# Will this change to a Trainium2 kernel pass its check?

The kernel runs 3 model parts in a row (granite350, mixerl, yuan) on the 8 cores of one Trainium2 chip. It is written with Tile and Bass and kept as a source tree under src/, which a build step joins into one file. The check builds it, runs it in the instruction-level simulator with the race detector on, and compares the outputs with a reference. The source before the change passes.

## The change

~~~diff
--- a/src/order.py
+++ b/src/order.py
@@ -1,37 +1,37 @@
 ORDER = [
-    ("consts",), ("squares", 0), ("scales", 0), ("prepare",), ("turn", 0, 0), ("squares", 1), ("turn", 1, 1), ("project", 0), ("rotate", 0),
-    ("scales", 1), ("squares", 2), ("split", 0), ("squares", 3), ("project", 1), ("rotate", 1), ("turn", 2, 0), ("split", 1), ("others",),
-    ("scales", 2), ("peak", 0, 0), ("row", 0), ("turn", 3, 1), ("peak", 1, 0), ("project", 2), ("rotate", 2), ("row", 1), ("scales", 3),
-    ("score", 0, 0), ("value", 0, 0), ("norm", 0), ("split", 2), ("squares", 4), ("project", 3), ("rotate", 3), ("scales", 4), ("mix", 0),
-    ("peak", 2, 0), ("turn", 4, 0), ("score", 1, 0), ("value", 1, 0), ("send", 0), ("squares", 5), ("norm", 1), ("peak", 2, 1), ("mix", 1),
-    ("split", 3), ("send", 1), ("scales", 5), ("row", 2), ("project", 4), ("rotate", 4), ("score", 2, 0), ("score", 2, 1), ("value", 2, 0),
-    ("value", 2, 1), ("turn", 5, 1), ("norm", 2), ("peak", 3, 0), ("mix", 2), ("split", 4), ("resid", 0), ("peak", 3, 1), ("project", 5),
-    ("rotate", 5), ("row", 3), ("clear", 0), ("send", 2), ("rturn", 0), ("resid", 1), ("turn", 6, 0), ("peak", 4, 0), ("score", 3, 0),
-    ("score", 3, 1), ("value", 3, 0), ("value", 3, 1), ("squares", 6), ("peak", 4, 1), ("split", 5), ("rturn", 1), ("peak", 4, 2), ("resid", 2),
-    ("peak", 4, 3), ("squares", 7), ("scales", 6), ("norm", 3), ("project", 6), ("rotate", 6), ("rturn", 2), ("row", 4), ("mix", 3), ("gscale", 0),
-    ("gate", 0), ("hid", 0), ("peak", 5, 0), ("score", 4, 0), ("score", 4, 1), ("value", 4, 0), ("score", 4, 2), ("value", 4, 1), ("value", 4, 2),
-    ("send", 3), ("hturn", 0), ("scales", 7), ("peak", 5, 1), ("norm", 4), ("turn", 7, 1), ("down", 0), ("dsend", 0), ("peak", 5, 2), ("split", 6),
-    ("mix", 4), ("gscale", 1), ("gate", 1), ("hid", 1), ("peak", 5, 3), ("project", 7), ("rotate", 7), ("hturn", 1), ("row", 5), ("gscale", 2),
-    ("gate", 2), ("hid", 2), ("peak", 6, 0), ("split", 7), ("down", 1), ("dsend", 1), ("peak", 6, 1), ("send", 4), ("hturn", 2), ("peak", 6, 2),
-    ("clear", 1), ("diag", 0), ("fold", 0, 0, 1), ("fold", 0, 1, 0), ("down", 2), ("dsend", 2), ("peak", 6, 3), ("score", 5, 0),
-    ("score", 5, 1), ("value", 5, 0), ("score", 5, 2), ("value", 5, 1), ("value", 5, 2), ("norm", 5), ("clear", 2), ("clear", 3), ("add", 0),
-    ("mstat", 0), ("diag", 1), ("fold", 1, 0, 1), ("fold", 1, 1, 0), ("row", 6), ("resid", 3), ("peak", 7, 0), ("rturn", 3), ("add", 1),
-    ("mstat", 1), ("peak", 7, 1), ("resid", 4), ("mix", 5), ("peak", 7, 2), ("add", 2), ("mstat", 2), ("peak", 7, 3),
-    ("diag", 2), ("fold", 2, 0, 1), ("fold", 2, 1, 0), ("rturn", 4), ("row", 7), ("mvec",), ("gscale", 3), ("gate", 3), ("hid", 3), ("send", 5),
-    ("score", 6, 0), ("score", 6, 1), ("value", 6, 0), ("score", 6, 2), ("value", 6, 1), ("score", 6, 3), ("value", 6, 2), ("value", 6, 3),
-    ("mcenter", 0), ("mscale", 0), ("mcenter", 1), ("mscale", 1), ("mcenter", 2), ("mscale", 2), ("norm", 6), ("diag", 3), ("fold", 3, 0, 1),
-    ("fold", 3, 1, 0), ("hturn", 3), ("mup", 0), ("mup", 1), ("mup", 2), ("down", 3), ("dsend", 3), ("mix", 6), ("mdn",), ("mout",),
-    ("resid", 5), ("gscale", 4), ("gate", 4), ("hid", 4), ("send", 6), ("diag", 4), ("fold", 4, 0, 1), ("fold", 4, 1, 0), ("rturn", 5),
+    ("consts",), ("turn", 0, 0), ("squares", 0), ("scales", 0), ("clear", 0), ("clear", 1), ("clear", 2), ("prepare",), ("turn", 1, 1),
+    ("project", 0), ("clear", 3), ("squares", 1), ("turn", 2, 0), ("scales", 1), ("squares", 2), ("rotate", 0), ("project", 1), ("scales", 2),
+    ("rotate", 1), ("squares", 3), ("project", 2), ("split", 0), ("scales", 3), ("rotate", 2), ("split", 1), ("peak", 0, 0), ("split", 2),
+    ("turn", 3, 1), ("row", 0), ("peak", 1, 0), ("row", 1), ("peak", 2, 0), ("score", 0, 0), ("peak", 2, 1), ("value", 0, 0), ("score", 1, 0),
+    ("norm", 0), ("row", 2), ("others",), ("diag", 0), ("mix", 0), ("value", 1, 0), ("score", 2, 0), ("norm", 1), ("send", 0), ("project", 3),
+    ("score", 2, 1), ("value", 2, 0), ("rotate", 3), ("mix", 1), ("value", 2, 1), ("send", 1), ("squares", 4), ("norm", 2), ("mix", 2),
+    ("turn", 4, 0), ("send", 2), ("squares", 5), ("scales", 4), ("turn", 5, 1), ("scales", 5), ("resid", 0), ("project", 4), ("rturn", 0),
+    ("resid", 1), ("project", 5), ("rturn", 1), ("resid", 2), ("rturn", 2), ("rotate", 4), ("split", 3), ("mvec",), ("gate", 0), ("squares", 6),
+    ("gscale", 0), ("rotate", 5), ("squares", 7), ("gscale", 1), ("hid", 0), ("gate", 1), ("scales", 6), ("gscale", 2), ("hid", 1), ("hturn", 0),
+    ("gate", 2), ("scales", 7), ("hid", 2), ("down", 0), ("hturn", 1), ("mprep",), ("down", 1), ("dsend", 0), ("hturn", 2), ("turn", 6, 0),
+    ("down", 2), ("dsend", 1), ("dsend", 2), ("split", 4), ("project", 6), ("split", 5), ("rotate", 6), ("add", 0), ("fold", 0, 0, 1), ("peak", 3, 0),
+    ("turn", 7, 1), ("add", 1), ("add", 2), ("fold", 0, 1, 0), ("diag", 1), ("split", 6), ("project", 7), ("fold", 1, 0, 1), ("home", 0),
+    ("rotate", 7), ("peak", 3, 1), ("fold", 1, 1, 0), ("diag", 2), ("row", 3), ("split", 7), ("mstat", 0), ("mstat", 1), ("mstat", 2), ("peak", 4, 0),
+    ("score", 3, 0), ("peak", 4, 1), ("fold", 2, 0, 1), ("peak", 4, 2), ("value", 3, 0), ("score", 3, 1), ("peak", 4, 3), ("value", 3, 1),
+    ("mcenter", 0), ("row", 4), ("mcenter", 1), ("score", 4, 0), ("mscale", 0), ("mcenter", 2), ("score", 4, 1), ("mup", 0), ("mscale", 1),
+    ("mup", 1), ("mscale", 2), ("mup", 2), ("norm", 3), ("value", 4, 0), ("mdn",), ("mix", 3), ("value", 4, 1), ("score", 4, 2), ("send", 3),
+    ("value", 4, 2), ("mout",), ("peak", 5, 0), ("fold", 2, 1, 0), ("diag", 3), ("fold", 3, 0, 1), ("norm", 4), ("mbias",), ("peak", 5, 1),
+    ("fold", 3, 1, 0), ("diag", 4), ("mix", 4), ("send", 4), ("fold", 4, 0, 1), ("peak", 5, 2), ("fold", 4, 1, 0), ("diag", 5), ("mcup", 0),
+    ("mdev",), ("mcup", 1), ("mrow",), ("mcup", 2), ("mcor", 0), ("mcup", 3), ("mcor", 1), ("peak", 5, 3), ("mcor", 2), ("mcor", 3), ("mcdn", 0),
+    ("mcdn", 1), ("mcdn", 2), ("fold", 5, 0, 1), ("madd", 0), ("mhand", 0), ("fold", 5, 1, 0), ("diag", 6), ("madd", 1), ("mhand", 1),
+    ("fold", 6, 0, 1), ("madd", 2), ("fold", 6, 1, 0), ("diag", 7), ("row", 5), ("fold", 7, 0, 1), ("peak", 6, 0), ("fold", 7, 1, 0), ("score", 5, 0),
+    ("score", 5, 1), ("value", 5, 0), ("score", 5, 2), ("value", 5, 1), ("peak", 6, 1), ("value", 5, 2), ("peak", 6, 2), ("norm", 5), ("peak", 6, 3),
+    ("mix", 5), ("send", 5), ("row", 6), ("peak", 7, 0), ("score", 6, 0), ("peak", 7, 1), ("score", 6, 1), ("value", 6, 0), ("peak", 7, 2),
+    ("score", 6, 2), ("value", 6, 1), ("score", 6, 3), ("peak", 7, 3), ("value", 6, 2), ("value", 6, 3), ("norm", 6), ("row", 7), ("mix", 6),
     ("score", 7, 0), ("score", 7, 1), ("value", 7, 0), ("score", 7, 2), ("value", 7, 1), ("score", 7, 3), ("value", 7, 2), ("value", 7, 3),
-    ("hturn", 4), ("diag", 5), ("fold", 5, 0, 1), ("fold", 5, 1, 0), ("norm", 7), ("down", 4), ("dsend", 4), ("add", 3), ("mix", 7),
-    ("gscale", 5), ("gate", 5), ("hid", 5), ("resid", 6), ("diag", 6), ("fold", 6, 0, 1), ("fold", 6, 1, 0), ("rturn", 6), ("hturn", 5),
-    ("diag", 7), ("fold", 7, 0, 1), ("fold", 7, 1, 0), ("send", 7), ("add", 4), ("mprep",), ("mdev",), ("mcup", 0), ("mcup", 1), ("mrow",),
-    ("mcor", 0), ("mcup", 2), ("mcor", 1), ("mcup", 3), ("mcor", 2), ("mcor", 3), ("mcdn", 0), ("mcdn", 1), ("resid", 7), ("mcdn", 2), ("mbias",),
-    ("madd", 0), ("rturn", 7), ("gscale", 6), ("gate", 6), ("hid", 6), ("madd", 1), ("mhand", 0), ("mhand", 1), ("home", 0), ("down", 5),
-    ("dsend", 5), ("hturn", 6), ("madd", 2), ("down", 6), ("dsend", 6), ("gscale", 7), ("gate", 7), ("hid", 7), ("hturn", 7), ("down", 7),
-    ("dsend", 7), ("home", 1), ("yscale",), ("ygate", 0), ("yrow",), ("yact", 0), ("ygate", 1), ("yact", 1), ("yhid", 0), ("ygate", 2), ("yact", 2),
+    ("norm", 7), ("mix", 7), ("yscale",), ("ygate", 0), ("yrow",), ("ygate", 1), ("yact", 0), ("yact", 1), ("yhid", 0), ("ygate", 2), ("yact", 2),
     ("yhid", 1), ("ygate", 3), ("yact", 3), ("yhid", 2), ("ygate", 4), ("yact", 4), ("yhid", 3), ("ygate", 5), ("yact", 5), ("yhid", 4), ("yhid", 5),
-    ("ydn", 0, 0), ("add", 5), ("ydn", 0, 1), ("add", 6), ("ydn", 1, 0), ("add", 7), ("home", 2), ("show", 0), ("show", 1), ("show", 2),
-    ("yadd", 0, 0), ("yadd", 0, 1), ("ydn", 1, 1), ("yadd", 1, 0), ("show", 3), ("yadd", 1, 1), ("show", 4),
+    ("ydn", 0, 0), ("ydn", 0, 1), ("ydn", 1, 0), ("yadd", 0, 0), ("ydn", 1, 1), ("yadd", 0, 1), ("resid", 3), ("yadd", 1, 0), ("rturn", 3),
+    ("resid", 4), ("resid", 5), ("yadd", 1, 1), ("rturn", 4), ("send", 6), ("rturn", 5), ("gscale", 3), ("gate", 3), ("hid", 3), ("send", 7),
+    ("hturn", 3), ("gscale", 4), ("gate", 4), ("gscale", 5), ("hid", 4), ("down", 3), ("hturn", 4), ("gate", 5), ("dsend", 3), ("hid", 5),
+    ("down", 4), ("hturn", 5), ("resid", 6), ("down", 5), ("dsend", 4), ("resid", 7), ("add", 3), ("rturn", 6), ("dsend", 5), ("rturn", 7),
+    ("add", 4), ("home", 1), ("gscale", 6), ("gate", 6), ("gscale", 7), ("hid", 6), ("add", 5), ("gate", 7), ("hid", 7), ("hturn", 6), ("down", 6),
+    ("hturn", 7), ("dsend", 6), ("down", 7), ("dsend", 7), ("add", 6), ("add", 7), ("home", 2), ("show", 0), ("show", 1), ("show", 2), ("show", 3),
+    ("show", 4),
 ]
 
~~~

## Review

The change puts the named steps of the list ORDER in src/order.py into another sequence. Which files make up src/, so that the reader of ORDER can be found?

~~~text
$ wc -l src/*
    1 src/NAME
  206 src/build.py
   69 src/common/arena.py
    7 src/common/banks.py
   16 src/common/columns.py
   29 src/common/consts.py
   13 src/common/exchange.py
   22 src/common/home.py
    7 src/common/isa.py
   20 src/common/kit.py
   44 src/common/parts.py
   19 src/common/pe.py
   20 src/common/rms.py
   11 src/common/stream.py
   14 src/common/swiglu.py
  105 src/granite350/attend.py
    7 src/granite350/config.py
   63 src/granite350/ffn.py
   12 src/granite350/finish.py
   72 src/granite350/front.py
   48 src/granite350/output.py
   41 src/granite350/plan.py
   27 src/granite350/prepare.py
   16 src/granite350/scales.py
   21 src/main.py
  103 src/mixerl/channels.py
    2 src/mixerl/config.py
   28 src/mixerl/finish.py
   32 src/mixerl/norm.py
   14 src/mixerl/plan.py
   14 src/mixerl/prepare.py
   63 src/mixerl/tokens.py
   36 src/order.py
   32 src/outputs.py
   28 src/schedule.py
    5 src/yuan/config.py
   31 src/yuan/down.py
   44 src/yuan/fold.py
   64 src/yuan/gate.py
   17 src/yuan/plan.py
 1423 total
~~~

The listing shows src/schedule.py with 28 lines and src/common/arena.py with 69 lines among the files of src/. How does src/schedule.py consume the ORDER list, and does it check or permute the steps?

~~~text
$ cat -n src/schedule.py | sed -n '1,28p'
1	from src import order, outputs
2	from src.common import consts, stream
3	from src.granite350 import attend, ffn, finish as granite_finish, front, output, plan as granite_plan, prepare, scales
4	from src.mixerl import channels, finish as mixer_finish, norm, plan as mixer_plan, prepare as mixer_prepare, tokens
5	from src.yuan import down, fold, gate, plan as yuan_plan
6	STEPS = {
7	    "consts": consts.emit, "clear": consts.clear, "home": outputs.send, "show": outputs.show,
8	    "prepare": prepare.fold, "others": prepare.others, "squares": scales.squares, "scales": scales.scales,
9	    "turn": front.turn, "project": front.project, "rotate": front.rotate, "split": front.split,
10	    "peak": attend.peak, "row": attend.row, "score": attend.score, "value": attend.value, "norm": attend.norm, "mix": attend.mix,
11	    "send": output.send_mix, "resid": output.residual, "rturn": output.turn,
12	    "gscale": ffn.scales, "gate": ffn.gate, "hid": ffn.hidden, "hturn": ffn.turn, "down": ffn.down, "dsend": ffn.send_parts, "add": granite_finish.add,
13	    "mvec": mixer_prepare.spread, "mstat": norm.stats, "mcenter": norm.center, "mscale": norm.scale, "mup": tokens.up, "mdn": tokens.down,
14	    "mout": tokens.hand_out, "mprep": channels.prepare, "mdev": channels.deviations, "mrow": channels.rows, "mcup": channels.up, "mcor": channels.correct,
15	    "mbias": channels.add_bias, "mcdn": channels.down,
16	    "madd": mixer_finish.add, "mhand": mixer_finish.hand_over,
17	    "diag": fold.diagonals, "fold": fold.fold, "yscale": gate.scales, "yrow": gate.rows, "ygate": gate.gate, "yact": gate.activate, "yhid": gate.hidden,
18	    "ydn": down.down, "yadd": down.add,
19	}
20	def run(k):
21	    for load in granite_plan.loads(k):
22	        stream.issue(k, load)
23	    stream.trickle(k, mixer_plan.loads(k) + yuan_plan.loads(k), 500)
24	    left = {"free": tuple((b, (k.pe, 0)) for b in range(8))}
25	    left["junk"], left["rotation"] = (k.act, 0), (k.dve, 0)
26	    at = (0, 0, 0, 0)
27	    for what, *args in order.ORDER:
28	        at = STEPS[what](k, *args, at, left)
~~~

The listing shows src/common/arena.py with 69 lines, a likely home of the memory placement. How does the arena place tiles, and does placement depend on the order of the steps?

~~~text
$ cat -n src/common/arena.py | sed -n '1,69p'
1	from types import SimpleNamespace
2	from src.common.isa import BANK, BF, F32, P
3	CONSTS = {
4	    "ident": ((128,), BF), "mask": ((128,), BF), "mask_t": ((2, 128), BF), "ones": ((128,), F32), "neg": ((128,), F32),
5	    "half": ((8,), F32), "onesb": ((128,), BF), "negb": ((128,), BF), "rows": ((128,), BF), "cols": ((45,), F32), "colb": ((16,), BF),
6	}
7	GRANITE_W = {"g_wo": ((8, 128), BF), "g_wgu": ((8, 512), BF), "g_wd": ((2, 1024), BF)}
8	MIXER_W = {"m_wtu": ((3, 512), BF), "m_wtd": ((4, 384), BF), "m_wup": ((8, 512), BF), "m_wdn": ((4, 1024), BF), "m_row": ((3, 128), BF), "m_vec": ((3, 128), BF)}
9	YUAN_W = {"y_w": ((8, 1376), BF), "y_wd": ((6, 2048), BF), "y_stage": ((3, 1376), BF), "y_fold": ((2, 344), F32), "y_dg": ((2, 128), BF)}
10	KEPT = {
11	    "m_bs": ((3, 6), F32), "m_bg": ((3, 8, 6), F32), "g_yall0": ((3, 1024), BF), "g_yall1": ((2, 1024), BF), "g_yall2": ((3, 1024), BF), "m_yall": ((3, 1024), BF),
12	    "g_y": ((8, 128), BF), "m_y": ((3, 128), BF), "g_part": ((3, 1024), BF), "g_parts": ((3, 8, 128), BF),
13	}
14	GRANITE_FRONT = {
15	    "g_x": ((8, 1024), BF), "g_wqkv": ((8, 256), BF), "g_gain": ((8,), BF), "g_ga": ((8,), F32), "g_cs": ((8, 2, 32), BF), "g_rstd": ((8,), F32), "g_xt": ((3, 8, 128), BF), "g_ss": ((8,), F32), "g_csr": ((3, 2, 32), F32), "g_t1": ((3, 2, 32), F32), "g_t2": ((3, 2, 32), F32),
16	    "g_qk": ((3, 192), BF), "g_q": ((8, 2, 128), BF), "g_k": ((1024,), BF), "g_v": ((8, 66), BF), "g_nmx": ((2, 2), F32),
17	    "g_nm": ((2,), BF), "g_p": ((8, 2, 128), BF), "g_rs": ((2,), F32), "g_mixn": ((128,), BF),
18	}
19	GRANITE_FFN = {
20	    "g_xs": ((8, 128), BF), "g_mix": ((8, 128), BF), "g_mixg": ((3, 8, 128), BF), "g_x1n": ((8, 128), F32), "g_x1b": ((2, 128), BF),
21	    "g_junk1": ((8, 128), BF), "g_x1": ((8, 65), F32), "g_x1g": ((3, 8, 65), F32), "g_hr": ((8,), F32), "g_cc": ((8,), F32),
22	    "g_th": ((256,), F32), "g_tmp": ((256,), F32), "g_hid": ((2, 256), BF), "g_hidt": ((2, 128), BF),
23	}
24	JUNK = {"y_w": YUAN_W["y_w"], "g_junk": ((1024,), BF)}
25	MIXER = {
26	    "m_h2g": ((8, 210), F32), "m_h": ((3, 128), F32), "m_hb": ((3, 128), BF), "m_u": ((4, 128), BF), "m_mv": ((3, 2), F32), "m_rs": ((3,), F32), "m_sh": ((3,), F32),
27	    "m_x2": ((3, 128), F32), "m_xb": ((3, 128), BF), "m_h2t": ((210,), F32), "m_hid": ((4, 384), BF), "m_srow": ((512,), BF), "m_bcol": ((4,), F32),
28	    "m_rh": ((2, 3), BF), "m_nm": ((3,), BF), "m_nrow": ((384,), BF), "m_rows": ((384,), F32), "m_junk": ((2, 128), BF), "y_t": ((130,), F32), "y_g": ((8, 130), F32),
29	    "m_parts": ((3, 8, 128), BF),
30	}
31	MIXER_PART = {"m_part": ((3, 1024), BF)}
32	MIXER_PRE = {"m_h2g": MIXER["m_h2g"], "m_pre": ((2, 384), F32)}
33	YUAN = {
34	    "y_hr": ((2,), F32), "y_r": ((2,), F32), "y_rh": ((2, 2), BF), "y_rows": ((256,), F32), "y_gh": ((3, 256), F32), "y_th": ((3, 256), F32),
35	    "y_hid": ((6, 256), BF),
36	}
37	YUAN_PARTS = {"y_part": ((4, 1024), BF), "y_parts": ((4, 8, 128), BF)}
38	YUAN_OUT = {"y_yall0": ((2, 8, 128), BF), "y_yall1": ((2, 8, 128), BF), "y_y": ((2, 2, 128), BF)}
39	LAYOUT = [
40	    ("consts", CONSTS, None), ("granite_w", GRANITE_W, None), ("mixer_w", MIXER_W, None), ("yuan_w", YUAN_W, None), ("kept", KEPT, None),
41	    ("junk", JUNK, "yuan_w"), ("front", GRANITE_FRONT, None), ("ffn", GRANITE_FFN, None), ("mixer", MIXER, "front"), ("mixer_part", MIXER_PART, "front"), ("mixer_pre", MIXER_PRE, "front"), ("yuan", {**MIXER, **YUAN}, "front"), ("yuan_out", YUAN_OUT, "front"),
42	    ("yuan_parts", YUAN_PARTS, "mixer_w"),
43	]
44	SIZE = {BF: 2, F32: 4}
45	def bytes_of(shape, dtype):
46	    n = SIZE[dtype]
47	    for d in shape:
48	        n *= d
49	    return (n + 31) // 32 * 32
50	def offsets():
51	    base, end, out = {}, 0, {}
52	    for region, tensors, on in LAYOUT:
53	        at = base[region] = end if on is None else base[on]
54	        for name, (shape, dtype) in tensors.items():
55	            out[name] = at
56	            at += bytes_of(shape, dtype)
57	        end = max(end, at)
58	    return out, end
59	def slab_of(nc):
60	    return nc.sbuf_tensor("slab", [P, offsets()[1] // 4], F32)
61	def open_slab(nc):
62	    table, size = offsets()
63	    start = nc.sbuf_base - size
64	    assert start % 32 == 0
65	    return SimpleNamespace(
66	        **{name: nc.alloc_sbuf_tensor_at(name, [P, *shape], dtype, offset=start + table[name])
67	           for name, (shape, dtype) in {name: x for _, tensors, _ in LAYOUT for name, x in tensors.items()}.items()})
68	def open_banks(nc):
69	    return [nc.alloc_psum_tensor(f"bank{i}", [P, BANK], F32) for i in range(8)]
~~~

src/schedule.py runs ORDER from the top, with line 28 threading at and the dictionary left; it shows no check. Arena lines 39-43 overlay mixer, mixer_part, mixer_pre, yuan and yuan_out on front, junk on yuan_w, yuan_parts on mixer_w. The hazards are overlays used too early and engine order. What does channels.prepare touch, now that mprep precedes project 6?

~~~text
$ cat -n src/mixerl/channels.py | sed -n '1,80p'
1	from src.common import banks, columns, exchange, parts, pe as group, rms
2	from src.common.isa import A, BF, F, P
3	from src.mixerl.config import EPS, TILES
4	def prepare(k, at, left):
5	    nc, m = k.nc, k.t
6	    pe, act, dve, pool = at
7	    nc.tensor.wait_ge(k.load["w_up"], 128)
8	    nc.tensor.wait_ge(*left["columns"])
9	    pair = [banks.take(k, left) for _ in range(2)]
10	    row, col = (k.banks[b] for b in pair)
11	    group.product(nc, row[0:1, :], [(m.colb[:, r : r + 1], m.m_wup[:, r]) for r in range(8)]).then_inc(k.pe, 1)
12	    for j in range(4):
13	        for r in range(8):
14	            mm = nc.tensor.matmul(col[:, j : j + 1], lhsT=m.m_wup[:, r, j * P : j * P + P], rhs=m.colb[:, 8 + r : 9 + r], start=j + r == 0, stop=j + r == 10)
15	    mm.then_inc(k.pe, 1)
16	    nc.scalar.wait_ge(k.pe, pe + 1)
17	    nc.scalar.copy(m.m_srow[0:1, :], row[0:1, :]).then_inc(k.act, 1)
18	    nc.vector.wait_ge(k.pe, pe + 2)
19	    nc.vector.tensor_tensor(out=m.m_bcol[:], in0=col[:, 0:4], in1=columns.cols(k, "b_up", 4), op=A.add).then_inc(k.dve, 1)
20	    left["s row"], left["bias columns"] = (k.act, act + 1), (k.dve, dve + 1)
21	    banks.give(left, pair[0], left["s row"])
22	    banks.give(left, pair[1], left["bias columns"])
23	    return pe + 2, act + 1, dve + 1, pool
24	def up(k, j, at, left):
25	    nc, m = k.nc, k.t
26	    bank = left["m_hid in", j] = banks.take(k, left)
27	    b = k.banks[bank][:, 0 : TILES * P]
28	    nc.tensor.wait_ge(k.h2_in, exchange.PIECE)
29	    for r in range(8):
30	        nc.tensor.matmul(b, lhsT=m.m_wup[:, r, j * P : j * P + P], rhs=m.m_h2g[:, r, 0:192].bitcast(BF), start=r == 0, stop=False)
31	    return at
32	def deviations(k, at, left):
33	    nc, m = k.nc, k.t
34	    pe, act, dve, pool = at
35	    nc.vector.wait_ge(k.h2_in, exchange.PIECE)
36	    for i in range(TILES):
37	        nc.vector.bn_aggr(out=m.m_mv[:, i], in_=m.m_h2g[:, :, 192 + 6 * i : 198 + 6 * i]).then_inc(k.dve, 1)
38	    nc.gpsimd.wait_ge(k.dve, dve + 3)
39	    rms.inverse_root(k, at, m.m_mv[:, :, 1], m.m_rs[:], EPS)
40	    nc.vector.wait_ge(k.dve, dve + 3)
41	    nc.vector.tensor_tensor(out=m.m_nm[:], in0=m.m_sh[:], in1=m.m_mv[:, :, 0], op=A.subtract).then_inc(k.dve, 1)
42	    nc.vector.wait_ge(k.pool, pool + 2)
43	    nc.vector.tensor_copy(m.m_rh[:, 0], m.m_rs[:]).then_inc(k.dve, 1)
44	    nc.vector.wait_ge(k.dve, dve + 5)
45	    nc.vector.tensor_tensor(out=m.m_rh[:, 1], in0=m.m_rs[:], in1=m.m_rh[:, 0], op=A.subtract).then_inc(k.dve, 1)
46	    left["m deviations"] = (k.dve, dve + 6)
47	    return pe, act, dve + 6, pool + 2
48	def rows(k, at, left):
49	    nc, m = k.nc, k.t
50	    pe, act, dve, pool = at
51	    pair = [banks.take(k, left) for _ in range(2)]
52	    b = [k.banks[x] for x in pair]
53	    nc.tensor.wait_ge(*left["m deviations"])
54	    for i in range(TILES):
55	        nc.tensor.matmul(b[0][0:1, i * P : i * P + P], lhsT=m.m_nm[:, i : i + 1], rhs=m.ident[:], start=i == 0, stop=i == TILES - 1)
56	    mm = group.spread(nc, b[1], [[m.m_rh[:, q, i : i + 1] for q in range(2)] for i in range(TILES)], m.ident)
57	    mm.then_inc(k.pe, 1)
58	    nc.scalar.wait_ge(k.pe, pe + 1)
59	    nc.scalar.copy(m.m_nrow[0:1, :], b[0][0:1, 0 : TILES * P]).then_inc(k.act, 1)
60	    nc.scalar.copy(m.m_rows[:], b[1][:, 0 : TILES * P]).then_inc(k.act, 1)
61	    left["n row"], left["r rows"] = (k.act, act + 1), (k.act, act + 2)
62	    banks.give(left, pair[0], left["n row"])
63	    banks.give(left, pair[1], left["r rows"])
64	    return pe + 1, act + 2, dve, pool
65	def correct(k, j, at, left):
66	    nc, m = k.nc, k.t
67	    pe, act, dve, pool = at
68	    bank = left["m_hid in", j]
69	    b, pre = k.banks[bank][:, 0 : TILES * P], m.m_pre[:, j % 2]
70	    nc.tensor.wait_ge(*left["s row"])
71	    nc.tensor.wait_ge(*left["n row"])
72	    nc.tensor.matmul(b, lhsT=m.m_srow[0:1, j * P : j * P + P], rhs=m.m_nrow[0:1, :], start=False, stop=True).then_inc(k.pe, 1)
73	    nc.vector.wait_ge(*left["r rows"])
74	    if j > 1:
75	        nc.vector.wait_ge(*left["hid", j - 2])
76	    nc.vector.wait_ge(k.pe, pe + 1)
77	    nc.vector.tensor_tensor(out=pre, in0=b, in1=m.m_rows[:], op=A.mult).then_inc(k.dve, 1)
78	    nc.scalar.wait_ge(*left["bias columns"])
79	    nc.scalar.wait_ge(k.dve, dve + 1)
80	    nc.scalar.activation(out=m.m_hid[:, j], in_=pre, func=F.Gelu_apprx_tanh, bias=m.m_bcol[:, j : j + 1]).then_inc(k.act, 1)
~~~

The arena places the mixer region at the base of front, so g_x and g_wqkv share bytes with mixer tensors. Which of the front tensors do turn, project, rotate and split read and write?

~~~text
$ cat -n src/granite350/front.py | sed -n '1,72p'
1	from src.common import banks, pe as group
2	from src.common.isa import A, BF, F, P
3	SLOTS = 3
4	def turn(k, t, on_act, at, left):
5	    nc, m, s = k.nc, k.t, t % SLOTS
6	    pe, act, dve, pool = at
7	    bank = left["front", t] = banks.take(k, left)
8	    b, to = k.banks[bank][:].bitcast(BF), m.g_xt[:, s].rearrange("p c n -> p (c n)")
9	    nc.tensor.wait_ge(*left["ident"])
10	    nc.tensor.wait_ge(k.load[f"x{t}"], 16)
11	    group.turn(nc, b, [m.g_x[:, t, c::8] for c in range(8)], m.ident).then_inc(k.pe, 1)
12	    if not on_act:
13	        nc.vector.wait_ge(k.pe, pe + 1)
14	        nc.vector.tensor_copy(to, b).then_inc(k.dve, 1)
15	        left["x turned", t] = (k.dve, dve + 1)
16	        return pe + 1, act, dve + 1, pool
17	    nc.scalar.wait_ge(k.pe, pe + 1)
18	    nc.scalar.copy(to, b).then_inc(k.act, 1)
19	    left["x turned", t] = (k.act, act + 1)
20	    return pe + 1, act + 1, dve, pool
21	def project(k, t, at, left):
22	    nc, m, s = k.nc, k.t, t % SLOTS
23	    pe, act, dve, pool = at
24	    qkv = k.banks[left["front", t]][:, 0:256]
25	    rstd = m.g_rstd[:, t : t + 1]
26	    nc.tensor.wait_ge(*left["x turned", t])
27	    for folded in left["w_qkv"]:
28	        nc.tensor.wait_ge(*folded)
29	    group.product(nc, qkv, [(m.g_xt[:, s, c], m.g_wqkv[:, c]) for c in range(8)]).then_inc(k.pe, 1)
30	    nc.gpsimd.wait_ge(*left["rstd", t])
31	    if t >= SLOTS:
32	        nc.gpsimd.wait_ge(*left["bank read", t - SLOTS])
33	    nc.gpsimd.wait_ge(k.load["cs0" if t < 3 else "cs1"], 32)
34	    nc.gpsimd.tensor_scalar(out=m.g_csr[:, s], in0=m.g_cs[:, t], scalar1=rstd, scalar2=None, op0=A.mult).then_inc(k.pool, 1)
35	    left["projected", t], left["scaled tables", t] = (k.pe, pe + 1), (k.pool, pool + 1)
36	    return pe + 1, act, dve, pool + 1
37	def rotate(k, t, at, left):
38	    nc, m, s = k.nc, k.t, t % SLOTS
39	    pe, act, dve, pool = at
40	    qkv = k.banks[left["front", t]][:, 0:256]
41	    nc.vector.wait_ge(*left["scaled tables", t])
42	    nc.vector.wait_ge(*left["projected", t])
43	    z = qkv[:, 0:192].rearrange("p (h s n) -> p h s n", h=3, s=2)
44	    cos = m.g_csr[:, s, 0:1].unsqueeze(1).broadcast_to([P, 3, 2, 32])
45	    nc.vector.wait_ge(*left["rotation"])
46	    nc.vector.tensor_tensor(out=m.g_t1[:], in0=z, in1=cos, op=A.mult).then_inc(k.dve, 1)
47	    sin = m.g_csr[:, s, 1:2].broadcast_to([P, 3, 32])
48	    for half in range(2):
49	        nc.vector.scalar_tensor_tensor(out=m.g_t2[:, :, half], in0=z[:, :, 1 - half], scalar=2.0 * half - 1.0, in1=sin, op0=A.mult, op1=A.mult).then_inc(k.dve, 1)
50	    nc.vector.wait_ge(k.dve, dve + 3)
51	    nc.vector.tensor_tensor(out=m.g_qk[:, s].rearrange("p (h s n) -> p h s n", h=3, s=2), in0=m.g_t1[:], in1=m.g_t2[:], op=A.add).then_inc(k.dve, 1)
52	    left["bank read", t] = (k.dve, dve + 3)
53	    left["rotated", t] = left["rotation"] = (k.dve, dve + 4)
54	    return pe, act, dve + 4, pool
55	def split(k, t, at, left):
56	    nc, m, s = k.nc, k.t, t % SLOTS
57	    pe, act, dve, pool = at
58	    b = k.banks[left["front", t]]
59	    bank = b[:].bitcast(BF)
60	    nc.scalar.wait_ge(*left["rstd", t])
61	    nc.scalar.wait_ge(*left["bank read", t])
62	    nc.scalar.activation(out=m.g_v[:, t, 0:64], in_=b[:, 192:256], func=F.Copy, scale=m.g_rstd[:, t : t + 1]).then_inc(k.act, 1)
63	    nc.tensor.wait_ge(*left["rotated", t])
64	    nc.tensor.wait_ge(k.act, act + 1)
65	    group.turn(nc, bank, [m.g_qk[:, s, h * 64 : h * 64 + 64] for h in range(3)], m.ident).then_inc(k.pe, 1)
66	    nc.scalar.wait_ge(k.pe, pe + 1)
67	    nc.scalar.copy(m.g_q[0:64, t].rearrange("p h n -> p (h n)"), bank[0:64, 0:256]).then_inc(k.act, 1)
68	    nc.scalar.copy(m.g_k[0:64, t * P : t * P + P], bank[0:64, 256:384]).then_inc(k.act, 1)
69	    left["v", t] = (k.act, act + 1)
70	    left["qk", t] = (k.act, act + 3)
71	    banks.give(left, left["front", t], left["qk", t])
72	    return pe + 1, act + 3, dve, pool
~~~

channels.prepare (lines 17 and 19) writes m_srow and m_bcol; project (line 29) reads g_wqkv. Arena lines 15, 25-27, 41 and 49 put the starts of g_wqkv and m_srow at byte 16384 of front, and mprep now precedes project 6 and 7: a main hazard. Who else writes g_wqkv, and what do prepare.fold and others set?

~~~text
$ cat -n src/granite350/prepare.py | sed -n '1,27p'
1	from src.common import banks, columns
2	from src.common.isa import A, F
3	def fold(k, at, left):
4	    nc, m = k.nc, k.t
5	    pe, act, dve, pool = at
6	    nc.vector.wait_ge(k.load["g_a"], 16)
7	    nc.vector.tensor_copy(m.g_ga[:], m.g_gain[:]).then_inc(k.dve, 1)
8	    for engine in (nc.vector, nc.scalar):
9	        engine.wait_ge(k.load["w_qkv"], 48)
10	        engine.wait_ge(k.dve, dve + 1)
11	    for c in range(8):
12	        w, gain = m.g_wqkv[:, c], m.g_ga[:, c : c + 1]
13	        if c % 2 == 0 or c == 7:
14	            nc.vector.tensor_scalar(out=w, in0=w, scalar1=gain, scalar2=None, op0=A.mult).then_inc(k.dve, 1)
15	        else:
16	            nc.scalar.activation(out=w, in_=w, func=F.Copy, scale=gain).then_inc(k.act, 1)
17	    left["w_qkv"] = (k.dve, dve + 6), (k.act, act + 3)
18	    return pe, act + 3, dve + 6, pool
19	def others(k, at, left):
20	    nc = k.nc
21	    nc.tensor.wait_ge(*left["ident"])
22	    nc.tensor.wait_ge(k.load["rows"], 128)
23	    bank = banks.take(k, left)
24	    at = columns.turn(k, k.banks[bank], at)
25	    left["columns"] = (k.dve, at[2])
26	    banks.give(left, bank, left["columns"])
27	    return at
~~~

front.project line 29 reads g_wqkv and channels lines 17, 19, 72 and 80 touch m_srow and m_bcol. Which lines in the whole of src/ name g_wqkv, w_qkv, m_srow, m_bcol, m_sh or m_mv?

~~~text
$ grep -rnE 'g_wqkv|w_qkv|m_srow|m_bcol|m_sh\b|m_mv|g_junk|\"columns\"|open_slab|slab_of' src
src/main.py:10:    with arena.slab_of(nc):
src/common/kit.py:5:    k = SimpleNamespace(tc=tc, nc=nc, ins=ins, t=arena.open_slab(nc), banks=arena.open_banks(nc), sends=0, credits=0)
src/common/arena.py:15:    "g_x": ((8, 1024), BF), "g_wqkv": ((8, 256), BF), "g_gain": ((8,), BF), "g_ga": ((8,), F32), "g_cs": ((8, 2, 32), BF), "g_rstd": ((8,), F32), "g_xt": ((3, 8, 128), BF), "g_ss": ((8,), F32), "g_csr": ((3, 2, 32), F32), "g_t1": ((3, 2, 32), F32), "g_t2": ((3, 2, 32), F32),
src/common/arena.py:21:    "g_junk1": ((8, 128), BF), "g_x1": ((8, 65), F32), "g_x1g": ((3, 8, 65), F32), "g_hr": ((8,), F32), "g_cc": ((8,), F32),
src/common/arena.py:24:JUNK = {"y_w": YUAN_W["y_w"], "g_junk": ((1024,), BF)}
src/common/arena.py:26:    "m_h2g": ((8, 210), F32), "m_h": ((3, 128), F32), "m_hb": ((3, 128), BF), "m_u": ((4, 128), BF), "m_mv": ((3, 2), F32), "m_rs": ((3,), F32), "m_sh": ((3,), F32),
src/common/arena.py:27:    "m_x2": ((3, 128), F32), "m_xb": ((3, 128), BF), "m_h2t": ((210,), F32), "m_hid": ((4, 384), BF), "m_srow": ((512,), BF), "m_bcol": ((4,), F32),
src/common/arena.py:59:def slab_of(nc):
src/common/arena.py:61:def open_slab(nc):
src/granite350/output.py:26:    nc.scalar.activation(out=m.g_junk1[:, t], in_=m.g_x1n[:, t], func=F.Square, scale=2.0**-4, accum_out=stat).then_inc(k.act, 1)
src/granite350/output.py:37:    nc.scalar.wait_ge(*left["columns"])
src/granite350/front.py:27:    for folded in left["w_qkv"]:
src/granite350/front.py:29:    group.product(nc, qkv, [(m.g_xt[:, s, c], m.g_wqkv[:, c]) for c in range(8)]).then_inc(k.pe, 1)
src/granite350/plan.py:10:SETS = {"w_qkv": 3, "g_a": 1, "cs0": 2, "cs1": 2, "xs": 1, "rows": 8, "w_o": 1, "w_gu": 2, "w_d": 1, **{f"x{t}": 1 for t in range(8)}}
src/granite350/plan.py:27:        yield "w_qkv", None, m.g_wqkv[:, :, a:b], g[n].rearrange("(p c) n -> p c n", p=P)
src/granite350/prepare.py:9:        engine.wait_ge(k.load["w_qkv"], 48)
src/granite350/prepare.py:12:        w, gain = m.g_wqkv[:, c], m.g_ga[:, c : c + 1]
src/granite350/prepare.py:17:    left["w_qkv"] = (k.dve, dve + 6), (k.act, act + 3)
src/granite350/prepare.py:25:    left["columns"] = (k.dve, at[2])
src/granite350/prepare.py:26:    banks.give(left, bank, left["columns"])
src/granite350/scales.py:9:    nc.scalar.activation(out=m.g_junk[:], in_=m.g_x[:, t], func=F.Square, scale=2.0**-5, accum_out=m.g_ss[:, t : t + 1]).then_inc(k.act, 1)
src/mixerl/tokens.py:39:        nc.vector.tensor_scalar(out=m.m_xb[:, i], in0=m.m_x2[:, i], scalar1=m.m_sh[:, i : i + 1], scalar2=None, op0=A.subtract).then_inc(k.dve, 1)
src/mixerl/tokens.py:50:    nc.scalar.wait_ge(*left["columns"])
src/mixerl/norm.py:15:    mean, var = m.m_mv[:, i, 0:1], m.m_mv[:, i, 1:2]
src/mixerl/norm.py:17:    nc.vector.bn_aggr(out=m.m_mv[:, i], in_=m.m_bg[:, i]).then_inc(k.dve, 1)
src/mixerl/norm.py:23:    nc.vector.tensor_tensor(out=m.m_sh[:, i : i + 1], in0=mean, in1=columns.col(k, "b_td", i), op=A.add).then_inc(k.dve, 1)
src/mixerl/channels.py:8:    nc.tensor.wait_ge(*left["columns"])
src/mixerl/channels.py:17:    nc.scalar.copy(m.m_srow[0:1, :], row[0:1, :]).then_inc(k.act, 1)
src/mixerl/channels.py:19:    nc.vector.tensor_tensor(out=m.m_bcol[:], in0=col[:, 0:4], in1=columns.cols(k, "b_up", 4), op=A.add).then_inc(k.dve, 1)
src/mixerl/channels.py:37:        nc.vector.bn_aggr(out=m.m_mv[:, i], in_=m.m_h2g[:, :, 192 + 6 * i : 198 + 6 * i]).then_inc(k.dve, 1)
src/mixerl/channels.py:39:    rms.inverse_root(k, at, m.m_mv[:, :, 1], m.m_rs[:], EPS)
src/mixerl/channels.py:41:    nc.vector.tensor_tensor(out=m.m_nm[:], in0=m.m_sh[:], in1=m.m_mv[:, :, 0], op=A.subtract).then_inc(k.dve, 1)
src/mixerl/channels.py:72:    nc.tensor.matmul(b, lhsT=m.m_srow[0:1, j * P : j * P + P], rhs=m.m_nrow[0:1, :], start=False, stop=True).then_inc(k.pe, 1)
src/mixerl/channels.py:80:    nc.scalar.activation(out=m.m_hid[:, j], in_=pre, func=F.Gelu_apprx_tanh, bias=m.m_bcol[:, j : j + 1]).then_inc(k.act, 1)
src/yuan/fold.py:8:    nc.gpsimd.wait_ge(*left["columns"])
src/yuan/fold.py:19:        engine.wait_ge(*left["diagonals", c] if on_pe else left["columns"])
~~~

In src/ the grep shows g_wqkv written by the load at granite plan line 27 and by prepare.fold lines 11-16; channels 17 and 19 write m_srow and m_bcol later. The arena's overlays share bytes under different names. Which lines of lib/concourse describe the reports on uninitialised, stale or foreign reads?

~~~text
$ grep -rnE 'another tensor|stale read|uninitiali[sz]ed|unwritten|overwritten by|now belongs|clobber' lib/concourse
(library or docs, not printed)
~~~

The grep pointed to bass_interp_rust.pyi lines 453-465, where a simulator option covers reads of unwritten or foreign bytes. What exactly does that stub say the option does, and is it on by default?

~~~text
$ cat -n lib/concourse/bass_interp_rust.pyi | sed -n '440,475p'
(library or docs, not printed)
~~~

The stub says that by default a read that meets unwritten bytes, or bytes of another tensor, raises; the option is off where a run does not test its data. channels.prepare waits for the load w_up and for columns. Does the mixer plan issue w_up with a wait that could hold mprep for ever?

~~~text
$ cat -n src/mixerl/plan.py | sed -n '1,14p'
1	from src.common.isa import P
2	ALL = ("core_a", "core_b", "hbm")
3	SPEC = {f"mixerl_{n}": (ALL,) for n in ("g_t0", "b_t0", "b_c0up", "b_c0down")}
4	SPEC |= {"mixerl_w_c0up": (None, ALL), "mixerl_w_c0down": (ALL, None)}
5	SETS = {"vec": 3, "w_tu": 3, "w_td": 2, "w_up": 8, "w_dn": 8}
6	def loads(k):
7	    m = k.t
8	    g = {n[len("mixerl_") :]: v for n, v in k.ins.items() if n.startswith("mixerl_")}
9	    rows = lambda name: g[name].rearrange("(c p) n -> p c n", p=P)
10	    out = [("vec", None, m.m_row[0:1, i], g[n].rearrange("(o n) -> o n", o=1)) for i, n in enumerate(("g_t0", "b_t0", "b_c0down"))]
11	    out += [("w_tu", None, m.m_wtu[:, c], rows("w_tu0")[:, c]) for c in range(3)]
12	    out += [("w_td", None, m.m_wtd[:, c : c + 2], rows("w_td0")[:, c : c + 2]) for c in (0, 2)]
13	    out += [("w_up", None, m.m_wup[:, c], rows("w_c0up")[:, c]) for c in range(8)]
14	    return out + [("w_dn", None, m.m_wdn[:, c, a : a + 512], rows("w_c0down")[:, c, a : a + 512]) for c in range(4) for a in (0, 512)]
~~~

The mprep overlay on g_wqkv has both sides read. The code of ydn, yadd, madd, mhand, norm and rms was not read, so those stay open. Does the changed kernel stop on the read of g_wqkv in project 6?

## Verdict

1. The change reorders ORDER. mprep formerly followed project 7; it now stands between hturn 1 and down 1, before project 6 and 7.
2. Layout (arena 15, 25-27, 41): front starts with g_x, 8*1024*2 = 16384 bytes, then g_wqkv, 4096 bytes, 16384-20480. Mixer shares that base: 6720+1536+768+1024+32+32+32+1536+768+864+3072 = 16384, so m_srow is 16384-17408 and m_bcol starts at 17408. Both lie inside g_wqkv.
3. channels 17 and 19 write m_srow (partition 0) and m_bcol; front 29 then reads every chunk of g_wqkv for project 6. The grep shows g_wqkv written by the plan's load (line 27) and prepare.fold, both before; nothing restores it. Program order was the guard.
4. A race there is closed: channels 16 and 18 wait on k.pe after project 5. Split 4 (front 64) makes the tensor engine wait on a later k.act count, and front 26 on a later k.dve count through turn 6 (lines 13-15), before project 6.
5. Blocking at mprep, before project 6: w_up carries no ready pair (mixer plan 13) and precedes the Yuan loads; others sets columns earlier.
6. Still open: ydn, yadd, madd, mhand, norm and rms were unread; weighed lower.
7. By the tracker stub (bass_interp_rust.pyi 461-463) a read of another tensor's bytes raises by default, unless the option is off for a run that does not test its data; so project 6 likely stops there.

Forecast: bad read.

## The check

~~~text
tile_stack_granite350_mixerl_yuan.py: 38 modules, 1256 lines
E   concourse.bass_interp.WorkerFailure: Worker process crashed during simulation: 1 (exit code 1), 2 (exit code 1), 3 (exit code 1), 4 (exit code 1), 5 (exit code 1), 6 (exit code 1), 8 (exit code 1)
E   Worker 1 raised RuntimeError: Attempt to read data for sbuf tensor timed_kernel/g_wqkv_131 (id: 44) accessed memory that's potentially conflicting with
E     - timed_kernel/m_srow_175 (debug: Some(OpDebugInfo(OpDebugInfoData { op_name: None, tensorizer_id: None, filename: Some("tile_stack_granite350_mixerl_yuan.py"), lineno: Some(1210), bass_funcname: Some("common_arena__open_slab"), kernel_name: Some("test_tile_stack_granite350_mixerl_yuan:timed_kernel"), 
E    [len(self.mem_ids) = 111]
E   caused by RuntimeError: in instruction I-1315: OpDebugInfo(OpDebugInfoData { op_name: None, tensorizer_id: None, filename: Some("tile_stack_granite350_mixerl_yuan.py"), lineno: Some(238), bass_funcname: Some("common_pe__product"), kernel_name: Some("test_tile_stack_granite350_mixerl_yuan:timed_kernel"), 
E   (The other workers' errors are in this exception's `raised`, and on stderr.)
1 failed
~~~

## Finding the cause

The message names g_wqkv read in pe.product while m_srow held its bytes, as foreseen. Which tiles do stats, center and scale write and what do they wait for?

~~~text
$ cat -n src/mixerl/norm.py | sed -n '1,32p'
1	from src.common import columns, exchange, rms
2	from src.common.isa import A
3	from src.mixerl.config import EPS
4	def stats(k, i, at, left):
5	    nc, m = k.nc, k.t
6	    pe, act, dve, pool = at
7	    nc.vector.wait_ge(*left["y0", i])
8	    nc.vector.bn_stats(out=m.m_bs[:, i], in_=m.g_y[:, i]).then_inc(k.dve, 1)
9	    nc.gpsimd.wait_ge(k.dve, dve + 1)
10	    exchange.gather(k, m.m_bg[:, i], m.m_bs[:, i], k.stat_in[i])
11	    return pe, act, dve + 1, pool
12	def center(k, i, at, left):
13	    nc, m = k.nc, k.t
14	    pe, act, dve, pool = at
15	    mean, var = m.m_mv[:, i, 0:1], m.m_mv[:, i, 1:2]
16	    nc.vector.wait_ge(k.stat_in[i], exchange.PIECE)
17	    nc.vector.bn_aggr(out=m.m_mv[:, i], in_=m.m_bg[:, i]).then_inc(k.dve, 1)
18	    nc.gpsimd.wait_ge(k.dve, dve + 1)
19	    rms.inverse_root(k, at, var, m.m_rs[:, i : i + 1], EPS)
20	    nc.vector.wait_ge(k.dve, dve + 1)
21	    nc.vector.wait_ge(*left["m_vec"])
22	    nc.vector.scalar_tensor_tensor(out=m.m_h[:, i], in0=m.g_y[:, i], scalar=mean, in1=m.m_vec[:, 0], op0=A.subtract, op1=A.mult).then_inc(k.dve, 1)
23	    nc.vector.tensor_tensor(out=m.m_sh[:, i : i + 1], in0=mean, in1=columns.col(k, "b_td", i), op=A.add).then_inc(k.dve, 1)
24	    left["centered", i], left["shift", i], left["deviation", i] = (k.dve, dve + 2), (k.dve, dve + 3), (k.pool, pool + 2)
25	    return pe, act, dve + 3, pool + 2
26	def scale(k, i, at, left):
27	    nc, m = k.nc, k.t
28	    nc.vector.wait_ge(*left["deviation", i])
29	    nc.vector.wait_ge(*left["centered", i])
30	    nc.vector.scalar_tensor_tensor(out=m.m_hb[:, i], in0=m.m_h[:, i], scalar=m.m_rs[:, i : i + 1], in1=m.m_vec[:, 1], op0=A.mult, op1=A.add).then_inc(k.dve, 1)
31	    left["h", i] = (k.dve, at[2] + 1)
32	    return at[0], at[1], at[2] + 1, at[3]
~~~

mprep must move behind project 7 and stay before mcor. Which lines of src/order.py hold mprep, the last projects, split 7 and mcor?

~~~text
$ grep -rnE 'mprep|"project", [67]|"split", 7|"mcor"|"turn", 7|"squares", 7|"mcup"' src/order.py
10:    ("gscale", 0), ("rotate", 5), ("squares", 7), ("gscale", 1), ("hid", 0), ("gate", 1), ("scales", 6), ("gscale", 2), ("hid", 1), ("hturn", 0),
11:    ("gate", 2), ("scales", 7), ("hid", 2), ("down", 0), ("hturn", 1), ("mprep",), ("down", 1), ("dsend", 0), ("hturn", 2), ("turn", 6, 0),
12:    ("down", 2), ("dsend", 1), ("dsend", 2), ("split", 4), ("project", 6), ("split", 5), ("rotate", 6), ("add", 0), ("fold", 0, 0, 1), ("peak", 3, 0),
13:    ("turn", 7, 1), ("add", 1), ("add", 2), ("fold", 0, 1, 0), ("diag", 1), ("split", 6), ("project", 7), ("fold", 1, 0, 1), ("home", 0),
14:    ("rotate", 7), ("peak", 3, 1), ("fold", 1, 1, 0), ("diag", 2), ("row", 3), ("split", 7), ("mstat", 0), ("mstat", 1), ("mstat", 2), ("peak", 4, 0),
19:    ("fold", 3, 1, 0), ("diag", 4), ("mix", 4), ("send", 4), ("fold", 4, 0, 1), ("peak", 5, 2), ("fold", 4, 1, 0), ("diag", 5), ("mcup", 0),
20:    ("mdev",), ("mcup", 1), ("mrow",), ("mcup", 2), ("mcor", 0), ("mcup", 3), ("mcor", 1), ("peak", 5, 3), ("mcor", 2), ("mcor", 3), ("mcdn", 0),
~~~

madd and mhand come after mcdn and were not read earlier. What do the mixer's add and hand_over wait for and write?

~~~text
$ cat -n src/mixerl/finish.py | sed -n '1,28p'
1	from src.common import banks, exchange, parts, pe as group
2	from src.common.isa import A, BF, F, P
3	def add(k, i, at, left):
4	    nc, m = k.nc, k.t
5	    (pe, act, dve, pool), bank = parts.collect(k, "m", i, at, left)
6	    nc.vector.wait_ge(*left["x2 + b"])
7	    nc.vector.wait_ge(k.pe, pe)
8	    nc.vector.tensor_tensor(out=m.m_y[:, i], in0=k.banks[bank][:, 0:P], in1=m.m_x2[:, i], op=A.add).then_inc(k.dve, 1)
9	    left["y1", i] = (k.dve, dve + 1)
10	    banks.give(left, bank, left["y1", i])
11	    return pe, act, dve + 1, pool
12	def hand_over(k, i, at, left):
13	    nc, m = k.nc, k.t
14	    pe, act, dve, pool = at
15	    bank = banks.take(k, left)
16	    b = k.banks[bank][:].bitcast(BF)[:, 0:P]
17	    nc.tensor.wait_ge(*left["y1", i])
18	    group.turn(nc, b, [m.m_y[:, i]], m.ident).then_inc(k.pe, 1)
19	    nc.scalar.wait_ge(*left["y1", i])
20	    nc.scalar.activation(out=m.m_junk[:, i], in_=m.m_y[:, i], func=F.Square, scale=2.0**-4, accum_out=m.y_t[:, P + i : P + i + 1]).then_inc(k.act, 1)
21	    nc.vector.wait_ge(k.pe, pe + 1)
22	    nc.vector.tensor_copy(m.y_t[:, i * 64 : i * 64 + 64].bitcast(BF), b).then_inc(k.dve, 1)
23	    banks.give(left, bank, (k.dve, dve + 1))
24	    if i == 1:
25	        nc.gpsimd.wait_ge(k.act, act + 1)
26	        nc.gpsimd.wait_ge(k.dve, dve + 1)
27	        exchange.gather(k, m.y_g[:], m.y_t[:], k.yt_in)
28	    return pe + 1, act + 1, dve + 1, pool
~~~

add 0 to 2 come ahead of project 7 and of mstat in the new ORDER. What do the Granite add lines set in left, and which bank do they return?

~~~text
$ cat -n src/granite350/finish.py | sed -n '1,12p'
1	from src.common import banks, parts
2	from src.common.isa import A, P
3	from src.granite350.config import RESIDUAL
4	def add(k, t, at, left):
5	    nc, m = k.nc, k.t
6	    (pe, act, dve, pool), bank = parts.collect(k, "g", t, at, left)
7	    nc.vector.wait_ge(k.pe, pe)
8	    nc.vector.scalar_tensor_tensor(out=m.g_y[:, t], in0=k.banks[bank][:, 0:P], scalar=RESIDUAL, in1=m.g_x1n[:, t], op0=A.mult, op1=A.add).then_inc(k.dve, 1)
9	    left["y0", t] = (k.dve, dve + 1)
10	    banks.give(left, bank, left["y0", t])
11	    parts.release(k, "g", t, left)
12	    return pe, act, dve + 1, pool
~~~

The four ydn steps and two of the four yadd steps precede resid 3 in the new ORDER, and their code was not read. Which banks do they hold and which left entries do they need?

~~~text
$ cat -n src/yuan/down.py | sed -n '1,31p'
1	from src.common import banks, exchange, parts
2	from src.common.isa import A, P
3	from src.yuan.config import BLOCKS
4	def down(k, i, h, at, left):
5	    nc, m = k.nc, k.t
6	    pe, act, dve, pool = at
7	    q = 2 * i + h
8	    nc.tensor.wait_ge(k.load["wd"], 384)
9	    pair = []
10	    for part in range(2):
11	        b = banks.take(k, left)
12	        pair.append(b)
13	        cols = slice(h * 1024 + part * 512, h * 1024 + part * 512 + 512)
14	        for j, (_, n) in enumerate(BLOCKS):
15	            if q + part == 0:
16	                nc.tensor.wait_ge(*left["y hidden", j])
17	            mm = nc.tensor.matmul(k.banks[b][:], lhsT=m.y_hid[0:n, j, i * P : i * P + P], rhs=m.y_wd[0:n, j, cols], start=j == 0, stop=j == len(BLOCKS) - 1)
18	        mm.then_inc(k.pe, 1)
19	    for engine in (nc.vector, nc.scalar):
20	        engine.wait_ge(*left["y scales"])
21	    return parts.spread(k, "y", q, (pe + 2, act, dve, pool), pair, left, pe + 2, m.y_r[:, i : i + 1])
22	def add(k, i, h, at, left):
23	    nc, m = k.nc, k.t
24	    q = 2 * i + h
25	    (pe, act, dve, pool), bank = parts.collect(k, "y", q, at, left)
26	    nc.vector.wait_ge(k.pe, pe)
27	    nc.vector.tensor_tensor(out=m.y_y[:, i, h], in0=k.banks[bank][:, 0:P], in1=m.m_y[:, i], op=A.add).then_inc(k.dve, 1)
28	    banks.give(left, bank, (k.dve, dve + 1))
29	    nc.gpsimd.wait_ge(k.dve, dve + 1)
30	    exchange.gather(k, (m.y_yall0, m.y_yall1)[i][:, h], m.y_y[:, i, h], k.y2_in[i])
31	    return pe, act, dve + 1, pool
~~~

The grep puts mprep in line 11 of src/order.py, project 6 in line 12, project 7 in line 13, split 7 in line 14, the first mcor in line 20. Norm, add and down read entries that earlier steps set; no second fault showed in those lines. Does the kernel pass once mprep stands behind the last read of g_wqkv?

The message names a read of g_wqkv in the product of src/common/pe.py on bytes that m_srow had written. Arena line 41 lays mixer on front; bytes 16384 to 17408 of both hold m_srow and the first chunks of g_wqkv, and m_bcol follows at 17408. Line 11 of the changed src/order.py puts mprep before project 6 (line 12) and project 7 (line 13). channels.prepare lines 17 and 19 therefore overwrite part of the folded weights, and front.project line 29 reads them again for tile 6. The earlier ORDER had mprep after project 7, so the weights were dead by then. The cure puts mprep after split 7 and before the first mcor in line 20, where its results are first used.

~~~diff
--- a/src/order.py
+++ b/src/order.py
@@ -8,10 +8,10 @@
     ("turn", 4, 0), ("send", 2), ("squares", 5), ("scales", 4), ("turn", 5, 1), ("scales", 5), ("resid", 0), ("project", 4), ("rturn", 0),
     ("resid", 1), ("project", 5), ("rturn", 1), ("resid", 2), ("rturn", 2), ("rotate", 4), ("split", 3), ("mvec",), ("gate", 0), ("squares", 6),
     ("gscale", 0), ("rotate", 5), ("squares", 7), ("gscale", 1), ("hid", 0), ("gate", 1), ("scales", 6), ("gscale", 2), ("hid", 1), ("hturn", 0),
-    ("gate", 2), ("scales", 7), ("hid", 2), ("down", 0), ("hturn", 1), ("mprep",), ("down", 1), ("dsend", 0), ("hturn", 2), ("turn", 6, 0),
+    ("gate", 2), ("scales", 7), ("hid", 2), ("down", 0), ("hturn", 1), ("down", 1), ("dsend", 0), ("hturn", 2), ("turn", 6, 0),
     ("down", 2), ("dsend", 1), ("dsend", 2), ("split", 4), ("project", 6), ("split", 5), ("rotate", 6), ("add", 0), ("fold", 0, 0, 1), ("peak", 3, 0),
     ("turn", 7, 1), ("add", 1), ("add", 2), ("fold", 0, 1, 0), ("diag", 1), ("split", 6), ("project", 7), ("fold", 1, 0, 1), ("home", 0),
-    ("rotate", 7), ("peak", 3, 1), ("fold", 1, 1, 0), ("diag", 2), ("row", 3), ("split", 7), ("mstat", 0), ("mstat", 1), ("mstat", 2), ("peak", 4, 0),
+    ("rotate", 7), ("peak", 3, 1), ("fold", 1, 1, 0), ("diag", 2), ("row", 3), ("split", 7), ("mstat", 0), ("mstat", 1), ("mstat", 2), ("mprep",), ("peak", 4, 0),
     ("score", 3, 0), ("peak", 4, 1), ("fold", 2, 0, 1), ("peak", 4, 2), ("value", 3, 0), ("score", 3, 1), ("peak", 4, 3), ("value", 3, 1),
     ("mcenter", 0), ("row", 4), ("mcenter", 1), ("score", 4, 0), ("mscale", 0), ("mcenter", 2), ("score", 4, 1), ("mup", 0), ("mscale", 1),
     ("mup", 1), ("mscale", 2), ("mup", 2), ("norm", 3), ("value", 4, 0), ("mdn",), ("mix", 3), ("value", 4, 1), ("score", 4, 2), ("send", 3),
~~~

Project 6 and 7 should read intact weights, and m_srow and m_bcol should be written only after project 7. The kernel likely passes. The remaining risk is a second fault in the later part of the new ORDER.

~~~text
tile_stack_granite350_mixerl_yuan.py: 38 modules, 1256 lines
Relative error of output 0 in the simulator: 1.579e-03
Relative error of output 1 in the simulator: 3.446e-03
Relative error of output 2 in the simulator: 4.530e-03
1 passed
~~~

The fix was run again with one part left out at a time (lines of the changed kernel):
- src/order.py:11: needed; without it: E   concourse.bass_interp.WorkerFailure: Worker process crashed during simulation: 1 (exit code 1), 2 (exit code 1), 3 (exit code 1), 4 (exit code 1), 5 (exit code 1), 6 (exit code 1), 7 (exit code 1)
- src/order.py:14: needed; without it: E   KeyError: 's row'

## Why

In src/common/arena.py the mixer region starts where front starts, so m_srow occupies bytes 16384 to 17408 of front, inside g_wqkv, and m_bcol follows there. The changed src/order.py put mprep before project 6 and project 7. channels.prepare then wrote both tiles over weights that front.project still had to read, and no later step loads or folds g_wqkv again. Worker 1 stopped in the product of src/common/pe.py, reading g_wqkv on bytes potentially conflicting with m_srow. With mprep moved behind split 7, the kernel passed; with the early mprep kept as well, workers crashed again. The printed message does not say which tile's projection stopped, and the runs do not isolate m_bcol's share.

In these runs, mprep ahead of the last two projections failed, while mprep behind project 7 and before the first mcor held.

Read before the verdict: src/schedule.py:1-28, src/common/arena.py:1-69, src/mixerl/channels.py:1-80, src/granite350/front.py:1-72, src/granite350/prepare.py:1-27, lib/concourse/bass_interp_rust.pyi:440-475, src/mixerl/plan.py:1-14.
